# Will this change to a Trainium2 kernel pass its check?

The kernel runs 3 model parts in a row (switch, bloom560, glmedge) on the 8 cores of one Trainium2 chip. It is written with Tile and Bass and kept as a source tree under src/, which a build step joins into one file. The check builds it, runs it in the instruction-level simulator with the race detector on, and compares the outputs with a reference. The source before the change passes.

## The change

~~~diff
--- a/src/bloom560/load.py
+++ b/src/bloom560/load.py
@@ -1,5 +1,3 @@
-from src.common import columns
-from src.common.kernel import src
 def load_qkv(k, zeros):
     st, a, ins = k.stream, k.a, k.ins
     k.pool.wait(k.nc.sync, zeros)
@@ -8,16 +6,6 @@
         st.load(a.wraw2, a.wraw2[:, i, :, :], w[0:768, :].rearrange("(p k) c -> p k c", p=128))
         st.load(a.wext2, a.wext2[0:42, i, :, :], w[768:1020, :].rearrange("(p k) c -> p k c", p=42))
         st.load(a.wext2, a.wext2[42:43, i, 0:4, :], w[1020:1024, :].rearrange("(p k) c -> p k c", p=1))
-    for ext, name in ((a.gx2, "bloom560_g_a"), (a.bx2, "bloom560_b_a")):
-        columns.direct(k, ext, name, 6, first=768, rows=42)
-        st.load(ext, ext[42:43, 0:4], ins[name][1020:1024].rearrange("(p k) -> p k", p=1))
-def load_vectors(k):
-    st, a, ins = k.stream, k.a, k.ins
-    for tile, name in ((a.ga2, "bloom560_g_a"), (a.ba2, "bloom560_b_a")):
-        columns.direct(k, tile, name, 6)
-    for tile, name in ((a.gm2, "bloom560_g_m"), (a.bm2, "bloom560_b_m")):
-        columns.direct(k, tile, name, 8)
-    st.load(a.slope2, a.slope2[:], src(ins["bloom560_slope"], 0, (0, 128), (1, 2)))
 def load_out_projection(k, halves):
     w = k.ins["bloom560_w_o"][:, :].rearrange("(k p) c -> p k c", p=128)
     for h in halves:
--- a/src/bloom560/outproj.py
+++ b/src/bloom560/outproj.py
@@ -1,5 +1,6 @@
 from src.bloom560.config import EPS, KT
 from src.common.arena import BF
+from src.common.columns import eight
 from src.common.kernel import ACTF, ALU
 from src.common.warm import warm
 HALVES = ((0, 512), (512, 1024))
@@ -43,7 +44,7 @@
             last = nc.tensor.transpose(zt[:, i, :], a.z3[:, t::KT], a.ident[:])
         pe.wait(eng, pe(last))
         for i, t in enumerate(tiles):
-            out, g, b = a.h3t[:, t, :], a.gm2f[:, t : t + 1], a.bm2f[:, t : t + 1]
+            out, g, b = a.h3t[:, t, :], eight(a, "bloom560_g_m", t), eight(a, "bloom560_b_m", t)
             if eng is s:
                 ready[t] = act, act(s.activation(out, zt[:, i, :], ACTF.Identity, bias=b, scale=g))
             else:
--- a/src/bloom560/plan.py
+++ b/src/bloom560/plan.py
@@ -17,8 +17,7 @@
     **stack(A0 + 38_944, ("y1b", [1024], BF), ("brow2", [2, 1024], BF), end=A0 + 45_088),
     **stack(
         A0 + 47_136,
-        ("slope2", [2], BF), ("ga2", [6], BF), ("ba2", [6], BF), ("gx2", [6], BF), ("bx2", [6], BF), ("ga2f", [6], F32), ("gx2f", [6], F32),
-        ("gm2", [8], BF), ("bm2", [8], BF), ("gm2f", [8], F32), ("bm2f", [8], F32), ("negm2", [16], F32), ("rec2", [8], F32), ("bias2", [4], F32), ("st2", [4, 6], F32), ("mv2", [2], F32), ("shift2", [1], F32), end=A0 + 48_160,
+        ("colv", [64], F32), ("ba2", [6], BF), ("bx2", [6], BF), ("negm2", [16], F32), ("rec2", [8], F32), ("bias2", [4], F32), ("st2", [4, 6], F32), ("mv2", [2], F32), ("shift2", [1], F32), end=A0 + 48_160,
     ),
 }
 
--- a/src/bloom560/prepare.py
+++ b/src/bloom560/prepare.py
@@ -4,8 +4,7 @@
 from src.common.kernel import ACTF, ALU
 def zero(k):
     a, g = k.a, k.nc.gpsimd
-    for tile in (a.gx2, a.bx2):
-        g.memset(tile[:], 0.0)
+    g.memset(a.six[:, 1024:], 0.0)
     return k.pool(g.memset(a.wext2[:, :, 4:6, :], 0.0))
 def pad(k):
     a, v = k.a, k.nc.vector
@@ -13,32 +12,29 @@
     v.memset(a.qa2[64:128, :], 0.0)
     v.memset(a.qb2[0:64, :], 0.0)
     k.dve(v.memset(a.v2[:, :, :, 64:65], 1.0))
-def alongside(k):
+def alongside(k, columned):
     a, g, v, s, pool, dve, act = k.a, k.nc.gpsimd, k.nc.vector, k.nc.scalar, k.pool, k.dve, k.act
     ints = a.alibi2[:, 1, :].bitcast(a.counti.dtype)
     pool.wait(v, pool(g.iota(ints, pattern=[[1, 1024]], base=-896, channel_multiplier=-1)))
-    dve.wait(v, dve(v.tensor_scalar_mul(a.alibi2[:, 0, :], ints, a.slope2[:, 0:1])))
+    dve.wait(v, columned)
+    dve.wait(s, columned)
+    dve.wait(v, dve(v.tensor_scalar_mul(a.alibi2[:, 0, :], ints, columns.slope(a, 0))))
     yield
-    scaled = dve(v.tensor_scalar_mul(a.alibi2[:, 1, :], ints, a.slope2[:, 1:2]))
+    scaled = dve(v.tensor_scalar_mul(a.alibi2[:, 1, :], ints, columns.slope(a, 1)))
     yield
     dve.wait(g, scaled)
     for h in range(2):
         out = a.alibi2[:, h, :]
         last = g.affine_select(out=out, in_=out, pattern=[[-1, 1024]], compare_op=ALU.is_ge, fill=-BIG, base=896, channel_multiplier=1)
     pool(last)
-    for f, b in ((a.ga2f, a.ga2), (a.gx2f, a.gx2), (a.gm2f, a.gm2)):
-        v.tensor_copy(f[:], b[:])
-    cast = dve(v.tensor_copy(a.bm2f[:], a.bm2[:]))
-    dve.wait(s, cast)
-    dve.wait(v, cast)
     scaled = None
     for t in range(KIN + 1):
         if scaled is not None:
             act.wait(v, scaled)
             out = a.wqkv2[0:43, t - 1, :, :]
-            dve(v.scalar_tensor_tensor(out, a.wext2[0:43, :, t - 1, :], a.gx2f[0:43, t - 1 : t], out, op0=ALU.mult, op1=ALU.add))
+            dve(v.scalar_tensor_tensor(out, a.wext2[0:43, :, t - 1, :], columns.ext(a, "bloom560_g_a", t - 1), out, op0=ALU.mult, op1=ALU.add))
         if t < KIN:
-            scaled = act(s.activation(a.wqkv2[:, t, :, :], a.wraw2[:, :, t, :], ACTF.Copy, scale=a.ga2f[:, t : t + 1]))
+            scaled = act(s.activation(a.wqkv2[:, t, :, :], a.wraw2[:, :, t, :], ACTF.Copy, scale=columns.six(a, "bloom560_g_a", t)))
         yield
 def biases(k):
     nc, a, v, pe, dve = k.nc, k.a, k.nc.vector, k.pe, k.dve
--- a/src/bloom560/sections.py
+++ b/src/bloom560/sections.py
@@ -42,10 +42,9 @@
     with section(
         k, "bloom_mlp",
         pe="ps zeros ones brow2 ident y0b got2 wo2 z3 h3t hid2 y1b " + " ".join(f"wd2_{i}" for i in range(8)),
-        act="ps zeros mv2 shift2 z3 h3t gm2f bm2f hid2 cols r3 gate3",
-        dve="g3 g3f w3u",
+        act="ps zeros mv2 shift2 z3 h3t hid2 cols r3 gate3",
+        dve="w3u colv",
     ):
-        gain = glm_load.load_gain(k)
         touch(k, pe="wo2 wu2_0 wu2_3 wu2_6 wu2_2 wu2_7 wd2_0 wd2_1", act="hid2", dve="z3 h3t")
         rest(k, "mix2")
         late = load.load_down(k, range(5, 8))
@@ -53,7 +52,7 @@
         warm(k, 2, 4)
         ticks = outproj.project(k)
         k.pe.wait(nc.sync, ticks[-1])
-        loaded = glm_load.load_gate_up(k) | {"g": gain}
+        loaded = glm_load.load_gate_up(k)
         ready = outproj.norm(k, ticks)
         glm_front.own_rows(k)
         finished(k, k.dve, "own3")
@@ -66,11 +65,11 @@
         fold.multiply("gate")
         finished(k, k.act, "w3g")
         fold.multiply("up")
-        finished(k, k.act, "g3f", "w3u")
+        finished(k, k.act, "w3u")
         fold.add("gate", range(8))
         done = mlp.down(k, gelu, late)
         warm(k, 3, 10)
         glm_front.scale(k, glm_front.round_rows(k, done, lambda: fold.add("up", range(4))))
-        finished(k, k.dve, *"ps st2 mv2 shift2 z3 h3t gm2f bm2f junk3 r3 strip3 w3g z4".split())
+        finished(k, k.dve, *"ps st2 mv2 shift2 z3 h3t junk3 r3 strip3 w3g z4".split())
         fold.add("up", range(4, 8))
 
--- a/src/common/columns.py
+++ b/src/common/columns.py
@@ -1,15 +1,53 @@
 from src.common.arena import BF
+SIXES, EIGHTS = ("bloom560_g_a", "bloom560_b_a", "switch_g_m"), ("bloom560_g_m", "bloom560_b_m", "glmedge_g_m", "glmedge_g_m")
+EXT, EIGHT, SLOPE = 18, 30, 62
 QUADS, ROWS = "bloom560_b_up", ("bloom560_b_q", "bloom560_b_k", "bloom560_b_v")
 AT = {QUADS: 0} | {name: 32 + i for i, name in enumerate(ROWS)}
 NT = 32 + len(ROWS)
-def direct(k, tile, name, n, first=0, rows=128):
-    vec = k.ins[name][:]
-    return k.stream.load(tile, tile[0:rows, 0:n], vec[first : first + rows * n].rearrange("(p c) -> p c", c=n))
-def load_turned(k):
-    a, st, ins = k.a, k.stream, k.ins
+def load_gain(k):
+    return k.stream.load(k.a.garow, k.a.garow[0:1, :], k.ins["switch_g_a"][:].unsqueeze(0))
+def turn_gain(k, out):
+    for i in range(6):
+        last = k.nc.tensor.matmul(out[:, i : i + 1], k.a.garow[0:1, i::6], k.a.ident[0:1, 0:1], start=True, stop=True)
+    return k.pe(last)
+def load_rows(k):
+    a, st, ins, got = k.a, k.stream, k.ins, []
+    for i, name in enumerate(SIXES):
+        vec = ins[name][:]
+        got.append(st.load(a.six, a.six[i : i + 1, 0 : vec.shape[0]], vec.unsqueeze(0)))
+    for i, name in enumerate(EIGHTS[:2]):
+        got.append(st.load(a.eight, a.eight[i : i + 1, :], ins[name][:].unsqueeze(0)))
+    got.append(st.load(a.eight, a.eight[2:4, :], ins["glmedge_g_m"][:].rearrange("(h f) -> h f", h=2)))
+    got.append(st.load(a.sloperow, a.sloperow[0:1, :], ins["bloom560_slope"][:].unsqueeze(0)))
     for i, name in enumerate(ROWS):
         st.load(a.vrows, a.vrows[i : i + 1, :], ins[name][:].unsqueeze(0))
     st.load(a.vquads, a.vquads[0:8, :], ins[QUADS][:].rearrange("(c f) -> c f", c=8))
+    return got
+def columns(k, out):
+    a, nc, v, ident = k.a, k.nc, k.nc.vector, k.a.ident
+    put = lambda at, rows, x, m=128: nc.tensor.matmul(out[0:m, at : at + rows], x, ident[0:rows, 0:rows], start=True, stop=True)
+    for i in range(6):
+        put(3 * i, 3, a.six[0:3, i:768:6])
+        put(EXT + 2 * i, 2, a.six[0:2, 768 + i : 768 + i + 6 * 42 + 1 : 6], 43)
+    for i in range(8):
+        put(EIGHT + 4 * i, 4, a.eight[0:4, i::8])
+    k.pe.wait(v, k.pe(nc.tensor.matmul(out[:, SLOPE : SLOPE + 2], a.ones[0:1, :], a.sloperow[0:1, :], start=True, stop=True)))
+    v.tensor_copy(a.colv[:, 0:EXT], out[:, 0:EXT])
+    v.tensor_copy(a.colv[0:43, EXT:EIGHT], out[0:43, EXT:EIGHT])
+    v.tensor_copy(a.ba2[:], out[:, 1:EXT:3])
+    v.tensor_copy(a.bx2[0:43, :], out[0:43, EXT + 1 : EIGHT : 2])
+    return k.dve(v.tensor_copy(a.colv[:, EIGHT:], out[:, EIGHT : SLOPE + 2]))
+def six(a, name, i):
+    at = 3 * i + SIXES.index(name)
+    return a.colv[:, at : at + 1]
+def ext(a, name, i):
+    at = EXT + 2 * i + SIXES.index(name)
+    return a.colv[0:43, at : at + 1]
+def eight(a, name, i, half=0):
+    at = EIGHT + 4 * i + EIGHTS.index(name) + half
+    return a.colv[:, at : at + 1]
+def slope(a, head):
+    return a.colv[:, SLOPE + head : SLOPE + head + 1]
 def turn(k, out):
     a, t, n, out = k.a, k.nc.tensor, len(ROWS), out.bitcast(BF)
     for i in range(4):
--- a/src/common/constants.py
+++ b/src/common/constants.py
@@ -1,12 +1,11 @@
-import concourse.bass as bass
-from src.common.arena import BF, C0, F32, stack
+from src.common.arena import BF, C0, F32, I32, stack
 from src.common.columns import NT
 from src.common.kernel import ALU
 PLAN = stack(
     C0,
     ("vrows", [128], BF), ("vquads", [512], BF),
     ("cols", [NT], F32),
-    ("ga1", [6], BF), ("gm1", [6], BF), ("ga1f", [6], F32), ("gm1f", [6], F32),
+    ("ga1f", [6], F32), ("index", [1], I32), ("sloperow", [2], BF),
     ("ident", [128], BF),
     ("flip", [128], BF),
     ("below", [128], BF),
@@ -14,22 +13,28 @@
     ("ones", [128], BF),
     ("zeros", [512], BF),
     ("same16", [16], BF),
-    ("side", [4], F32),
-    ("sides", [2], F32),
+    ("side", [2], F32),
 )
-ALL = "side ident flip below blocks ones zeros count pos16 counti"
+ALL = "side ident flip below blocks ones zeros count pos16 counti row16 same16 owner"
 def ramp(k, tile, fill, compare, pattern, base=0, step=1):
     return k.nc.gpsimd.affine_select(out=tile, in_=tile, pattern=pattern, compare_op=compare, fill=fill, base=base, channel_multiplier=step)
 def begin(k):
     a, g, pool = k.a, k.nc.gpsimd, k.pool
+    numbers(k, pool(g.iota(a.counti[:, 252:253], pattern=[[0, 1]], base=0, channel_multiplier=1)))
     g.memset(a.zeros[:], 0.0)
     g.memset(a.side[:], 1.0)
     pool.wait(g, pool(g.memset(a.ident[:], 0.0)))
     ramp(k, a.ident[:], 1.0, ALU.not_equal, [[-1, 128]])
-    for i in range(3):
-        base, step = (-64, 1) if i == 1 else (63, -1)
+    for i in range(2):
+        base, step = (-64, 1) if i else (63, -1)
         last = ramp(k, a.side[:, i : i + 1], 0.0, ALU.is_ge, [[0, 1]], base=base, step=step)
     return pool(last)
+def numbers(k, counted):
+    a, v, dve = k.a, k.nc.vector, k.dve
+    k.pool.wait(v, counted)
+    v.tensor_scalar(a.counti[:, 253:254], a.counti[:, 252:253], 15, None, op0=ALU.bitwise_and)
+    dve.wait(v, dve(v.tensor_scalar(a.counti[:, 254:255], a.counti[:, 252:253], 2, 7, op0=ALU.logical_shift_right, op1=ALU.bitwise_and)))
+    dve(v.tensor_copy(a.row16[:, 0:2], a.counti[:, 253:255]))
 def build(k):
     a, g, pool = k.a, k.nc.gpsimd, k.pool
     for tile in (a.flip, a.below, a.blocks):
@@ -44,14 +49,7 @@
     pool.wait(g, pool(g.tensor_copy(a.count[:], a.counti[:])))
     pool.wait(g, pool(g.iota(a.counti[:, 0:32], pattern=[[16, 2], [1, 16]], base=0, channel_multiplier=0)))
     pool.wait(g, pool(g.tensor_copy(a.pos16[:].rearrange("p a j -> p (a j)"), a.counti[:, 0:32])))
-    return pool(g.iota(a.counti[:, 0:1], pattern=[[0, 1]], base=0, channel_multiplier=1))
-def sides(k, early):
-    k.pool.wait(k.nc.vector, early)
-    return k.dve(k.nc.vector.tensor_copy(k.a.sides[:], k.a.side[:, bass.ds(k.half, 2)]))
-def build_rows(k):
-    a, v, dve = k.a, k.nc.vector, k.dve
-    dve.wait(v, dve(v.tensor_scalar(a.counti[:, 0:1], a.counti[:, 0:1], 15, None, op0=ALU.bitwise_and)))
-    dve.wait(v, dve(v.tensor_copy(a.row16[:, 0:1], a.counti[:, 0:1])))
-    v.tensor_scalar(a.same16[:], a.count[:, 0:16], a.row16[:, 0:1], None, op0=ALU.is_equal)
-    return dve(v.tensor_scalar(a.row16[:, 1:2], a.row16[:, 0:1], 16.0, None, op0=ALU.add))
+    g.tensor_scalar(a.same16[:], a.count[:, 0:16], a.row16[:, 0:1], None, op0=ALU.is_equal)
+    pool.wait(g, pool(g.tensor_scalar(a.owner[:], a.count[:, 0:8].unsqueeze(2).broadcast_to([128, 8, 16]), a.row16[:, 1:2], None, op0=ALU.is_equal)))
+    return pool(g.tensor_scalar(a.row16[:, 1:2], a.row16[:, 0:1], 16.0, None, op0=ALU.add))
 
--- a/src/common/kernel.py
+++ b/src/common/kernel.py
@@ -1,5 +1,6 @@
 import concourse.bass as bass
 from concourse import mybir
+from src.common.arena import I32
 from src.common.order import Counter
 from src.common.stream import Stream
 ALU, ACTF, AX = mybir.AluOpType, mybir.ActivationFunctionType, mybir.AxisListType
@@ -11,14 +12,11 @@
         self.stream = Stream(tc)
         self.pool, self.pe = Counter(tc, "pool", nc.gpsimd), Counter(tc, "pe", nc.tensor)
         self.act, self.dve = Counter(tc, "act", nc.scalar), Counter(tc, "dve", nc.vector)
-        self.pid = nc.vector.partition_id()
-        self.half = self.pid % 2
-        self.half_t = nc.tensor.partition_id() % 2
-    def find_half(self):
-        self.half_s = self.nc.scalar.partition_id() % 2
-    def find_index(self):
-        self.pid_sp = self.nc.sync.partition_id()
-        self.half_sp = self.pid_sp % 2
+    def load_index(self):
+        return self.stream.load(self.a.index, self.a.index[0:1, 0:1], self.nc.partition_id_tensor[0:1, 0:1].bitcast(I32))
+    def find(self, engine, ticket):
+        engine.wait_ge(*ticket)
+        return engine.value_load(self.a.index[0:1, 0:1], min_val=0, max_val=7)
 def src(ap, offset, *dims):
     return bass.AP(ap, offset, [list(d) for d in dims])
 def chain(nc, out, pairs):
--- a/src/glmedge/load.py
+++ b/src/glmedge/load.py
@@ -1,6 +1,3 @@
-def load_gain(k):
-    st, a, g = k.stream, k.a, k.ins["glmedge_g_m"]
-    return [st.load(a.g3, a.g3[:, h, :], g[1024 * h : 1024 * h + 1024].rearrange("(p k) -> p k", p=128)) for h in range(2)]
 def load_gate_up(k):
     st, a, got = k.stream, k.a, {}
     for name, tile in (("gate", a.w3g), ("up", a.w3u)):
--- a/src/glmedge/mlp.py
+++ b/src/glmedge/mlp.py
@@ -1,4 +1,5 @@
 from src.common.arena import BF
+from src.common.columns import eight
 from src.common.kernel import ACTF, ALU
 from src.common.order import finished
 from src.common.stream import landed
@@ -7,14 +8,11 @@
 class Fold:
     def __init__(self, k, loaded):
         self.k, self.loaded, self.ticks = k, loaded, {}
-        landed(k.nc.vector, *loaded["g"])
-        self.gain = k.dve(k.nc.vector.tensor_copy(k.a.g3f[:], k.a.g3[:]))
     def multiply(self, name):
         k, s = self.k, self.k.nc.scalar
-        k.dve.wait(s, self.gain)
         landed(s, self.loaded[name][0])
         w = k.a.w3g if name == "gate" else k.a.w3u
-        self.ticks[name] = [k.act(s.activation(w[:, 0, t, :], w[:, 0, t, :], ACTF.Copy, scale=k.a.g3f[:, 0, t : t + 1])) for t in range(KT)]
+        self.ticks[name] = [k.act(s.activation(w[:, 0, t, :], w[:, 0, t, :], ACTF.Copy, scale=eight(k.a, "glmedge_g_m", t))) for t in range(KT)]
     def add(self, name, tiles):
         k, v = self.k, self.k.nc.vector
         if 0 in tiles:
@@ -22,7 +20,7 @@
         w = k.a.w3g if name == "gate" else k.a.w3u
         for t in tiles:
             k.act.wait(v, self.ticks[name][t])
-            last = v.scalar_tensor_tensor(w[:, 0, t, :], w[:, 1, t, :], k.a.g3f[:, 1, t : t + 1], w[:, 0, t, :], op0=ALU.mult, op1=ALU.add)
+            last = v.scalar_tensor_tensor(w[:, 0, t, :], w[:, 1, t, :], eight(k.a, "glmedge_g_m", t, 1), w[:, 0, t, :], op0=ALU.mult, op1=ALU.add)
         k.dve(last)
 def turn(k):
     nc, a, act = k.nc, k.a, k.act
--- a/src/glmedge/plan.py
+++ b/src/glmedge/plan.py
@@ -9,7 +9,7 @@
     **stack(A0 + 45_088, ("x4n", [1024], BF)),
     **stack(
         A0 + 38_400,
-        ("own3", [128], BF), ("r3", [2], F32), ("g3", [2, 8], BF), ("g3f", [2, 8], F32),
+        ("own3", [128], BF), ("r3", [2], F32),
         end=A0 + 38_944,
     ),
     **stack(A0 + 48_160, ("strip3", [240], BF)),
--- a/src/schedule.py
+++ b/src/schedule.py
@@ -13,8 +13,8 @@
         exchange(k, [(a.got1[:], a.mix1[:])], rearrange=HEADS)
         switch.dispatch(k)
         exchange(k, [(a.sent_in[:], a.sent[:])], rearrange=ROWS, sizes=dict(j=16))
+        switch.expert(k)
         flag = read_flag(k)
-        switch.expert(k)
         exchange(k, [(a.back_in[:], a.back[:])], rearrange=ROWS, sizes=dict(j=16))
         fallback(k, flag)
         bloom.begin(k)
--- a/src/switch/experts.py
+++ b/src/switch/experts.py
@@ -1,3 +1,4 @@
+from src.common.columns import six
 from src.common.kernel import ACTF, ALU, chain
 from src.switch.config import FT, KT, SLOTS
 from src.switch.outproj import WIDE
@@ -12,7 +13,7 @@
         eng, c = (nc.scalar, k.act) if on_act else (nc.vector, k.dve)
         pe.wait(eng, pe(last))
         for t in tiles:
-            scale = a.gm1f[:, t : t + 1]
+            scale = six(a, "switch_g_m", t)
             ins = nc.scalar.activation(a.hc[:, t, :], outs[t], ACTF.Copy, scale=scale) if on_act else nc.vector.tensor_scalar_mul(a.hc[:, t, :], outs[t], scale)
             ticks.append((c, c(ins)))
     return ticks
--- a/src/switch/fallback.py
+++ b/src/switch/fallback.py
@@ -1,5 +1,6 @@
 import concourse.bass as bass
 from src.common.arena import BF
+from src.common.columns import six
 from src.common.kernel import ACTF, ALU, chain
 from src.switch.config import E, FT, KT
 from src.switch.outproj import WIDE
@@ -9,7 +10,7 @@
     for t in range(KT):
         nc.tensor.transpose(turned[:, 128 * t : 128 * t + 128], a.h1[:, t::KT], a.ident[:])
     for t in range(KT):
-        nc.vector.tensor_scalar_mul(a.ft[:, t, :], turned[:, 128 * t : 128 * t + 128], a.gm1f[:, t : t + 1])
+        nc.vector.tensor_scalar_mul(a.ft[:, t, :], turned[:, 128 * t : 128 * t + 128], six(a, "switch_g_m", t))
     nc.vector.memset(a.facc[:], 0.0)
 def part(k, e, m):
     nc, a, ins, out = k.nc, k.a, k.ins, k.a.bank(3)
@@ -21,7 +22,7 @@
         chain(nc, out[:, 128 * i : 128 * i + 128], ((a.fw[:, i, t, :], a.ft[:, t, :]) for t in range(KT)))
     nc.scalar.activation(a.frelu[:], out[:, 0:128], ACTF.Relu)
     nc.vector.tensor_tensor(a.fhid[:], a.frelu[:], out[:, 128:256], op=ALU.mult)
-    nc.vector.tensor_copy(a.fgate[:], a.gownf[:, bass.ds(e, 1)])
+    nc.vector.tensor_copy(a.fgate[:], a.gown[:, bass.ds(e, 1)])
     for lo, hi in WIDE:
         y = a.ps[:, 2048 + lo : 2048 + hi]
         nc.tensor.matmul(y, a.fhid[:], a.fd[:, lo:hi], start=True, stop=True)
--- a/src/switch/front.py
+++ b/src/switch/front.py
@@ -3,11 +3,9 @@
 from src.common.norm import mean_square
 from src.switch.config import D, EPS, KT
 TURNED = (0, 4, 5)
-def load_x(k, j):
-    half, i = j // 2, 2 * (j % 2)
-    x = k.ins["switch_x"][512 * half : 512 * half + 512, :].rearrange("(p i) f -> p i f", i=4)
-    ticket = k.stream.load(k.a.x1all, k.a.x1all[:, 2 * j : 2 * j + 2, :], x[:, i : i + 2, :])
-    return {2 * j: ticket, 2 * j + 1: ticket}
+def load_x(k, n):
+    x = k.ins["switch_x"][512 * n : 512 * n + 512, :].rearrange("(p i) f -> p i f", i=4)
+    return dict.fromkeys(range(4 * n, 4 * n + 4), k.stream.load(k.a.x1all, k.a.x1all[:, 4 * n : 4 * n + 4, :], x))
 class Tokens:
     def __init__(self, k, got):
         self.k, self.got, self.ticks = k, got, {}
--- a/src/switch/plan.py
+++ b/src/switch/plan.py
@@ -4,7 +4,7 @@
 N0 = WU2 + 37_376
 PLAN = {
     **stack(E0, ("w_e_gate", [6, 1536], BF), ("w_e_up", [6, 1536], BF), ("w_e_down", [12, 768], BF), end=WU2),
-    **stack(N0, ("w_raw", [3, 6, 192], BF)),
+    **stack(N0, ("w_raw", [3, 6, 192], BF), ("six", [1032], BF), ("eight", [1024], BF), end=N0 + 11_520),
     **stack(N0 + 11_520, ("wo1", [8, 768], BF), end=WU2 + 65_536),
     **stack(WU2 + 28_672, ("xo", [768], BF)),
     **stack(WU2 + 30_720, ("bias_a", [1920], BF), ("bias_b", [1408], BF), end=N0),
@@ -19,6 +19,7 @@
         ("sent_in", [2, 768], BF), ("back_in", [2, 768], BF),
     ),
     **stack(WU2 + 21_504, ("junk_v", [768], BF), ("junk_s", [768], BF)),
+    **stack(WU2 + 16_384, ("garow", [768], BF)),
     **stack(
         A0,
         ("h1", [768], BF), ("sent", [2, 768], BF), ("hc", [6, SLOTS], BF), ("hid1", [12, 192], BF), ("eo", [2, 768], BF),
@@ -40,7 +41,7 @@
     ("pos16", [2, 16], F32),
     ("row16", [2], F32),
     ("counti", [256], I32),
-    ("gown", [8], BF), ("gownf", [8], F32), ("gall", [8, 8], BF), ("mown", [8], BF), ("mall", [8, 8], BF), ("sums", [8], F32), ("mine", [8], BF), ("core", [1], F32), ("owner", [8, 16], BF), ("split", [8, 8], BF),
+    ("gown", [8], BF), ("gall", [8, 8], BF), ("mown", [8], BF), ("mall", [8, 8], BF), ("sums", [8], F32), ("mine", [8], BF), ("owner", [8, 16], BF), ("split", [8, 8], BF),
     ("rank", [8], F32), ("val", [2, 2], F32), ("nrow", [2], F32), ("nrowb", [2], BF), ("cnt", [64], F32), ("selg", [2, 128], BF), ("ncmax", [12], F32), ("flag", [2], I32), end=WU2 + 65_536,
 )
 
--- a/src/switch/qkv.py
+++ b/src/switch/qkv.py
@@ -7,11 +7,17 @@
 def tiles(half, back=False):
     x = half.rearrange("p (t u) -> p t u", t=4)
     return (x[:, :, ::-1] if back else x).rearrange("p t (q i) -> p t q i", i=4)
-def load_w(k, names):
+def load_w(k):
     a, ins = k.a, k.ins
-    return {m: k.stream.load(a.w_raw, a.w_raw[:, m, :, :], ins[f"switch_w_{'qkv'[m]}"][:, :].rearrange("(p k) c -> p k c", p=128)) for m in names}
+    return {m: k.stream.load(a.w_raw, a.w_raw[:, m, :, :], ins[f"switch_w_{'qkv'[m]}"][:, :].rearrange("(p k) c -> p k c", p=128)) for m in (K, Q, V)}
+def own_first(k, got, half):
+    g, w, ticks = k.nc.gpsimd, k.a.w_raw, {}
+    for m in (K, Q, V):
+        g.wait_ge(*got[m])
+        ticks[m] = k.pool(g.tensor_copy(w[:, m, :, 0:64], w[:, m, :, bass.ds(half * 128, 64)]))
+    return ticks
 def heads(k, m, t):
-    return k.a.w_raw[:, m, t, bass.ds(k.half_t * 64, 128)]
+    return k.a.w_raw[:, m, t, 0:128]
 def project(k, m, n, tokens):
     nc, a = k.nc, k.a
     for t in range(KT):
@@ -31,9 +37,9 @@
 def own(k, n, ready):
     cols = slice(512 * n, 512 * n + 512)
     ready[0].wait(k.nc.vector, ready[1])
-    return k.dve(k.nc.vector.tensor_scalar_mul(k.a.qa1[:, cols], k.a.qf1[:, cols], k.a.sides[:, 0:1]))
+    return k.dve(k.nc.vector.tensor_scalar_mul(k.a.qa1[:, cols], k.a.qf1[:, cols], k.a.side[:, 0:1]))
 def shared(k):
-    return k.dve(k.nc.vector.tensor_scalar_mul(k.a.qb1[:], k.a.qf1[:, bass.ds(k.half * 512, 512)], k.a.sides[:, 1:2]))
+    return k.dve(k.nc.vector.tensor_scalar_mul(k.a.qb1[:], k.a.qf1[:, bass.ds(k.half * 512, 512)], k.a.side[:, 1:2]))
 VALUES = (2, 5)
 def project_v(k, n, tokens, parts):
     nc, a = k.nc, k.a
@@ -47,8 +53,5 @@
     a, s = k.a, k.nc.scalar
     k.pe.wait(s, projected)
     k.pool.wait(s, ones)
-    v = a.bank(VALUES[n]).rearrange("p (i c) -> p i c", i=4)
-    for head, at in ((0, k.half_s * 64), (1, 64 - k.half_s * 64)):
-        last = s.copy(a.v1[:, 4 * n : 4 * n + 4, head, 0:64], v[:, :, bass.ds(at, 64)])
-    return k.act(last)
+    return k.act(s.copy(a.v1[:, 4 * n : 4 * n + 4, :, 0:64], a.bank(VALUES[n]).rearrange("p (i h c) -> p i h c", i=4, h=2)))
 
--- a/src/switch/route.py
+++ b/src/switch/route.py
@@ -10,14 +10,10 @@
 def masks(k):
     nc, a, v, dve, ps = k.nc, k.a, k.nc.vector, k.dve, k.a.bank(7)
     warm(k, 6, 1)
-    v.tensor_copy(a.gownf[:], a.gown[:])
-    v.tensor_scalar(a.mall[:], a.gall[:], 0.0, None, op0=ALU.not_equal)
-    dve.wait(v, dve(v.tensor_scalar(a.counti[:, 1:2], a.counti[:, 0:1], 2, 7, op0=ALU.logical_shift_right, op1=ALU.bitwise_and)))
-    v.tensor_copy(a.core[:], a.counti[:, 1:2])
     v.tensor_scalar(a.mown[:], a.gown[:], 0.0, None, op0=ALU.not_equal)
+    dve.wait(v, dve(v.tensor_scalar(a.mall[:], a.gall[:], 0.0, None, op0=ALU.not_equal)))
     dve.wait(v, dve(v.tensor_reduce(a.sums[:], a.mall[:].rearrange("p i c -> p c i"), axis=AX.X, op=ALU.add)))
     v.tensor_copy(a.mine[:, 0:1], a.sums[:, bass.ds(k.pid, 1)])
-    dve.wait(v, dve(v.tensor_scalar(a.owner[:], a.count[:, 0:8].unsqueeze(2).broadcast_to([128, 8, 16]), a.core[:], None, op0=ALU.is_equal)))
     dve.wait(nc.tensor, dve(v.tensor_tensor(a.split[:], a.owner[:, :, 0:8], a.sums[:].unsqueeze(1).broadcast_to([128, 8, 8]), op=ALU.mult)))
     nc.tensor.matmul(ps[:, 0:8], a.below[:], a.mown[:], start=True, stop=True)
     nc.tensor.matmul(ps[:, 16:17], a.owner[:].rearrange("p d j -> p (d j)"), a.mine[:, 0:1], start=True, stop=True)
@@ -39,8 +35,7 @@
         last = v.tensor_tensor(sel, wide(a.rank[:]), pos, op=ALU.is_equal)
     dve(last)
     pe.wait(v, before)
-    v.tensor_copy(a.nrow[:, 1:2], ps[:, 17:18])
-    overflow(k)
+    dve(v.tensor_copy(a.nrow[:, 1:2], ps[:, 17:18]))
 def gated(k):
     a, v = k.a, k.nc.vector
     for h in range(2):
@@ -59,6 +54,7 @@
 def overflow(k):
     a, v, dve = k.a, k.nc.vector, k.dve
     one = lambda i: a.ncmax[0:1, i : i + 1]
+    dve.wait(v, dve.n)
     v.tensor_reduce(one(9), a.cnt[0:1, :], axis=AX.X, op=ALU.max)
     dve.wait(v, dve(v.tensor_reduce(a.ncmax[0:1, 0:8], a.cnt[0:1, :].rearrange("p (r c) -> p c r", c=8), axis=AX.X, op=ALU.add)))
     dve.wait(v, dve(v.tensor_reduce(one(8), a.ncmax[0:1, 0:8], axis=AX.X, op=ALU.max)))
@@ -66,6 +62,7 @@
     dve.wait(v, dve(v.tensor_scalar(one(9), one(9), float(WINDOW), None, op0=ALU.is_gt)))
     dve.wait(v, dve(v.tensor_tensor(one(10), one(8), one(9), op=ALU.max)))
     dve(v.tensor_copy(a.flag[0:1, 0:1], one(10)))
+    yield
 def turn(k, ready):
     nc, a, v = k.nc, k.a, k.nc.vector
     bank = a.bank(7, dtype=BF)
--- a/src/switch/sections.py
+++ b/src/switch/sections.py
@@ -1,51 +1,52 @@
+from itertools import chain
 from src.bloom560 import load as bloom_load
 from src.bloom560 import prepare
 from src.common import columns, constants
 from src.common.norm import LN_EXP
 from src.common.order import finished, section
-from src.common.stream import landed, rest, resume
+from src.common.stream import rest, resume
 from src.common.warm import touch, warm
 from src.switch import attention, experts, front, load, outproj, qkv, route
 def attend(k):
     nc, a = k.nc, k.a
     with section(
         k, "switch_attention",
-        pe="ps ident zeros x1all h1t w_raw qa1 qb1 k1 p1 pt1 v1 nat1 flip",
+        pe="ps ident zeros garow x1all h1t w_raw qa1 qb1 k1 p1 pt1 v1 nat1 flip",
         act="ps x1all junk_s r1 ga1f h1t qf1 k1 v1 s1 negm1 p1 pt1 mix1",
-        dve="ps ga1 ga1f x1all junk_v r1 h1t side sides k1 qf1 qa1 qb1 bias_a bias_b s1 negm1 pt1 rec1 nat1 mix1",
-        pool=constants.ALL + " gx2 bx2 wext2 v1 mix1",
+        dve="ps counti row16 ga1f x1all junk_v r1 h1t side k1 qf1 qa1 qb1 bias_a bias_b s1 negm1 pt1 rec1 nat1 mix1",
+        pool=constants.ALL + " w_raw six wext2 v1 mix1",
     ):
         nc.scalar.preload_act_table_set(LN_EXP)
-        k.find_half()
         first = constants.begin(k)
         k.pool.wait(nc.tensor, first)
         warm(k, 3, 10)
-        got_x = front.load_x(k, 0) | front.load_x(k, 1)
-        got_c = columns.direct(k, a.ga1, "switch_g_a", 6)
-        got_x |= front.load_x(k, 2)
-        got_w = qkv.load_w(k, (qkv.K,))
-        got_x |= front.load_x(k, 3)
-        got_w |= qkv.load_w(k, (qkv.Q, qkv.V))
+        got_i = k.load_index()
+        got_x = front.load_x(k, 0)
+        got_g = columns.load_gain(k)
+        got_x |= front.load_x(k, 1)
+        got_w = qkv.load_w(k)
+        k.pid, k.pid_sp = k.find(nc.vector, got_i), k.find(nc.sync, got_i)
+        k.half, k.half_s, k.half_sp = k.pid % 2, k.find(nc.scalar, got_i) % 2, k.pid_sp % 2
+        got_w = qkv.own_first(k, got_w, k.find(nc.gpsimd, got_i) % 2)
         x = front.Tokens(k, got_x)
-        sides = constants.sides(k, first)
         for i in range(4):
             x.square(i)
             if i % 2:
                 x.rstd(i // 2)
-        nc.vector.wait_ge(*got_c)
-        gain = k.dve(nc.vector.tensor_copy(a.ga1f[:], a.ga1[:]))
+        nc.tensor.wait_ge(*got_g)
+        k.pe.wait(nc.vector, columns.turn_gain(k, a.bank(1)))
+        gain = k.dve(nc.vector.tensor_copy(a.ga1f[:], a.bank(1)[:, 0:6]))
         k.dve.wait(nc.scalar, gain)
         for i in range(4):
             x.scale(i)
             if i % 2:
                 x.turn(i // 2)
-        k.find_index()
         got_b = load.load_bias(k)
         load.load_out_projection(k)
         load.load_own_tokens(k)
         route.load_gates(k)
-        columns.direct(k, a.gm1, "switch_g_m", 6)
         load.load_expert(k, "gate")
+        got_v = columns.load_rows(k)
         load.load_expert(k, "up")
         x.square(4)
         k.dve.wait(nc.vector, gain)
@@ -54,9 +55,9 @@
         x.rstd(2)
         x.out(0, 0)
         x.out(0, 2)
-        landed(nc.tensor, got_w[qkv.K])
+        k.pool.wait(nc.tensor, got_w[qkv.K])
         first_k = qkv.project(k, qkv.K, 0, x)
-        landed(nc.tensor, got_w[qkv.Q])
+        k.pool.wait(nc.tensor, got_w[qkv.Q])
         first_q = qkv.project(k, qkv.Q, 0, x)
         x.square(6)
         x.square(7)
@@ -70,18 +71,16 @@
         late = constants.build(k)
         zeros = k.pool(nc.gpsimd.memset(a.mix1[:], 0.0))
         bloom_load.load_qkv(k, prepare.zero(k))
-        bloom_load.load_vectors(k)
-        columns.load_turned(k)
         bloom_load.load_up(k, (0,))
         keys = [qkv.keys(k, 0, first_k, on_act=True)]
         for b in range(3):
             x.out(1, b)
-        landed(nc.tensor, got_w[qkv.V])
+        k.pool.wait(nc.tensor, got_w[qkv.V])
         keys[0][0].wait(nc.tensor, keys[0][1])
         qkv.project_v(k, 0, x, range(2))
         second_k = qkv.project(k, qkv.K, 1, x)
         queries = qkv.queries(k, 0, first_q, on_act=True)
-        k.dve.wait(nc.vector, sides)
+        k.pool.wait(nc.vector, first)
         own = qkv.own(k, 0, queries)
         first_v = qkv.project_v(k, 0, x, range(2, 4))
         keys.append(qkv.keys(k, 1, second_k, on_act=True))
@@ -98,44 +97,43 @@
         k, "switch_dispatch",
         pe="ps ident selg compact xo got1 wo1 sel h1 zeros below mown owner mine ones split blocks nrowb",
         act="ps zeros junk_s rr h1",
-        dve="ps gown gownf mown rank sel pos16 selg gall mall sums mine core owner split nrow nrowb cnt ncmax row16 same16 counti gm1 gm1f val compact count comb expand h1 rr",
+        dve="ps gown mown rank sel pos16 selg gall mall sums mine owner split nrow nrowb cnt row16 val compact count comb expand h1 rr",
     ):
         rest(k, "mix1")
         bloom_load.load_up(k, (1,))
         bloom_load.load_out_projection(k, (0,))
         route.masks(k)
         route.sender(k)
-        finished(k, k.dve, "flag")
         outproj.begin(k)
         touch(k, pe="wo1", act="sent", dve="h1", bank=6, spare=5)
         warm(k, 6, 2)
-        constants.build_rows(k)
-        route.gated(k)
-        k.dve(k.nc.vector.tensor_copy(a.gm1f[:], a.gm1[:]))
-        ready = route.receiver(k)
         outproj.select(k, outproj.project(k))
         finished(k, k.act, "sent")
         finished(k, k.dve, "sent")
         resume(k)
-        route.turn(k, ready)
-        warm(k, 6, 8)
+        warm(k, 6, 10)
+        route.gated(k)
+        route.turn(k, route.receiver(k))
 def expert(k):
     nc, a = k.nc, k.a
     with section(
         k, "switch_experts",
-        pe="ps sent_in compact hc w_e_gate w_e_up hid1 w_e_down expand eo zeros",
-        act="ps zeros gm1f hc relu1 eo back wraw2 ga2f wqkv2",
-        dve="ps gm1f hc relu1 hid1 eo back alibi2 slope2 ga2 gx2 gm2 bm2 ga2f gx2f gm2f bm2f wqkv2 wext2",
+        pe="ps six eight sloperow ones ident sent_in compact hc w_e_gate w_e_up hid1 w_e_down expand eo zeros",
+        act="ps zeros colv hc relu1 eo back wraw2 wqkv2",
+        dve="ps colv ba2 bx2 cnt ncmax flag hc relu1 hid1 eo back alibi2 wqkv2 wext2",
         pool="hid1 alibi2",
     ):
         touch(k, pe="compact", act="hc relu1", dve="hid1", spare=5)
-        warm(k, 6, 5)
+        columned = columns.columns(k, a.bank(7))
+        warm(k, 6, 2)
         tail = k.pool(nc.gpsimd.memset(a.hid1[:, :, experts.SLOTS :], 0.0))
         got_down = load.load_expert(k, "down")
         bloom_load.load_out_projection(k, (1,))
-        bloom_load.load_up(k, (3, 4, 5, 6))
+        bloom_load.load_up(k, (3, 4))
+        k.pe.wait(nc.sync, k.pe.n)
+        bloom_load.load_up(k, (5, 6))
         ready = experts.compaction(k)
-        aside = prepare.alongside(k)
+        aside = chain(prepare.alongside(k, columned), route.overflow(k))
         hid = experts.gate_up(k, ready, aside)
         for _ in aside:
             pass
~~~

## Review

The diff turns most of the gain vectors into bank 7 of PSUM early in the experts section and changes src/switch/experts.py at an import and at the scale operand. This read is to show which banks compaction and gate_up use, which engine reads hc scales, and what each of them waits for.

~~~text
$ cat -n src/switch/experts.py | sed -n '1,70p'
1	from src.common.kernel import ACTF, ALU, chain
2	from src.switch.config import FT, KT, SLOTS
3	from src.switch.outproj import WIDE
4	def compaction(k):
5	    nc, a, pe = k.nc, k.a, k.pe
6	    ticks = []
7	    for bank, tiles in ((2, (0, 1)), (3, (2, 3)), (4, (4,)), (7, (5,))):
8	        outs = {t: a.bank(bank)[:, 256 * (t % 2) : 256 * (t % 2) + SLOTS] for t in tiles}
9	        for t in tiles:
10	            last = chain(nc, outs[t], ((a.sent_in[:, h, t::KT], a.compact[:, h, 0:SLOTS]) for h in range(2)))
11	        on_act = bank in (2, 4)
12	        eng, c = (nc.scalar, k.act) if on_act else (nc.vector, k.dve)
13	        pe.wait(eng, pe(last))
14	        for t in tiles:
15	            scale = a.gm1f[:, t : t + 1]
16	            ins = nc.scalar.activation(a.hc[:, t, :], outs[t], ACTF.Copy, scale=scale) if on_act else nc.vector.tensor_scalar_mul(a.hc[:, t, :], outs[t], scale)
17	            ticks.append((c, c(ins)))
18	    return ticks
19	def gate_up(k, ready, aside):
20	    nc, a, pe, dve, v, s = k.nc, k.a, k.pe, k.dve, k.nc.vector, k.nc.scalar
21	    ticks = []
22	    def arriving():
23	        for t, (c, tick) in enumerate(ready):
24	            c.wait(nc.tensor, tick)
25	            yield a.w_e_gate[:, t, 0::FT], a.hc[:, t, :]
26	    for m in range(FT):
27	        out, cols = a.bank((6, 5, 4, 7)[m % 4]), slice(m, None, FT)
28	        if m >= 4:
29	            dve.wait(nc.tensor, ticks[m - 4])
30	        if m:
31	            chain(nc, out[:, 0:SLOTS], ((a.w_e_gate[:, t, cols], a.hc[:, t, :]) for t in range(KT)))
32	        else:
33	            for t, (w, x) in enumerate(arriving()):
34	                nc.tensor.matmul(out[:, 0:SLOTS], w, x, start=t == 0, stop=t == KT - 1)
35	        tick = pe(chain(nc, out[:, 256 : 256 + SLOTS], ((a.w_e_up[:, t, cols], a.hc[:, t, :]) for t in range(KT))))
36	        pe.wait(s, tick)
37	        if m >= 2:
38	            dve.wait(s, ticks[m - 2])
39	        k.act.wait(v, k.act(s.activation(a.relu1[:, m % 2, :], out[:, 0:SLOTS], ACTF.Relu)))
40	        ticks.append(dve(v.tensor_tensor(a.hid1[:, m, 0:SLOTS], a.relu1[:, m % 2, :], out[:, 256 : 256 + SLOTS], op=ALU.mult)))
41	        next(aside, None)
42	    return ticks
43	def down(k, hid, zeros, got):
44	    nc, a, pe = k.nc, k.a, k.pe
45	    k.pool.wait(nc.tensor, zeros)
46	    done = []
47	    for (lo, hi), low, high in zip(WIDE, (2, 3), (4, 7)):
48	        first, second = a.bank(low)[:, 0 : hi - lo], a.bank(high)[:, 0 : hi - lo]
49	        for m in range(FT):
50	            k.dve.wait(nc.tensor, hid[m])
51	            if lo == 0 and m % 4 == 0:
52	                nc.tensor.wait_ge(*got[m // 4])
53	            last = nc.tensor.matmul(first, a.hid1[:, m, 0:128], a.w_e_down[:, m, lo:hi], start=m == 0, stop=m == FT - 1)
54	        pe.wait(nc.scalar, pe(last))
55	        done.append((k.act, k.act(nc.scalar.copy(a.eo[:, 0, lo:hi], first))))
56	        for m in range(FT):
57	            part = second[64 * (m % 2) : 64 * (m % 2) + 64, :]
58	            last = nc.tensor.matmul(part, a.hid1[:, m, 128:192], a.w_e_down[:, m, lo:hi], start=m < 2, stop=m >= FT - 2)
59	        pe.wait(nc.vector, pe(last))
60	        done.append((k.dve, k.dve(nc.vector.tensor_copy(a.eo[:, 1, lo:hi], second))))
61	    return done
62	def expand(k, hid, done):
63	    nc, a, pe, dve = k.nc, k.a, k.pe, k.dve
64	    dve.wait(nc.tensor, hid[FT - 1])
65	    for (lo, hi), ready, banks in zip(WIDE, (done[:2], done[2:]), ((5, 6), (3, 3))):
66	        for c, tick in ready:
67	            c.wait(nc.tensor, tick)
68	        for h in range(2):
69	            out = a.bank(banks[h])[:, (hi - lo) * h * (lo > 0) : (hi - lo) * (h * (lo > 0) + 1)]
70	            last = chain(nc, out, ((a.expand[:, s, h, :], a.eo[:, s, lo:hi]) for s in range(2)))
~~~

Compaction, lines 5 to 17, puts scale reads on Scalar for banks 2 and 4 and on Vector for banks 3 and 7, each after the PE wait of line 13. In the diff, columned is awaited by Scalar inside alongside, whose generator first runs at line 41. Does src/common/order.py, named in the diff's imports, give section, Counter or finished any ordering between engines inside one section?

~~~text
$ cat -n src/common/order.py | sed -n '1,80p'
1	from contextlib import contextmanager
2	class Counter:
3	    def __init__(self, tc, name, engine):
4	        self.sem, self.engine, self.n = tc.alloc_semaphore(name), engine, 0
5	        self.seen = {}
6	    def __call__(self, ins, by=1):
7	        ins.then_inc(self.sem, by)
8	        self.n += by
9	        return self.n
10	    def wait(self, engine, tick):
11	        if tick > self.seen.get(engine, 0):
12	            engine.wait_ge(self.sem, tick)
13	            self.seen[engine] = tick
14	    def reset(self):
15	        self.n, self.seen = 0, {}
16	def finished(k, counter, *names):
17	    k.early.setdefault((counter.sem, counter.n), []).extend(getattr(k.a, x)[:] for x in names)
18	@contextmanager
19	def section(k, name, **uses):
20	    counters = dict(pe=k.pe, act=k.act, dve=k.dve, pool=k.pool)
21	    for c in counters.values():
22	        c.reset()
23	    k.stream.reset()
24	    k.early, done = {}, {}
25	    with k.tc.tile_critical(name=name, done=done):
26	        yield
27	        for which, names in uses.items():
28	            c = counters[which]
29	            assert c.n, (name, which)
30	            done.setdefault((c.sem, c.n), []).extend(getattr(k.a, x)[:] for x in names.split())
31	        for key, tensors in (*k.early.items(), *k.stream.done.items()):
32	            done.setdefault(key, []).extend(tensors)
~~~

Nothing in order.py lines 16 to 32 issues a wait between engines inside a section; there such a wait comes from Counter.wait (lines 10 to 13) or a direct wait_ge, and counts restart per section. Open hazards: Scalar or Vector reading colv before the copies end, PE rewriting bank 7, colv placement. From line 10, which places in src make any engine wait on the dve count?

~~~text
$ grep -rnE 'dve\.wait\(|landed\(s|ready\[0\]\.wait|c\.wait\(' src
src/bloom560/sections.py:35:        k.dve.wait(k.nc.sync, biases)
src/bloom560/front.py:13:    dve.wait(s, two)
src/bloom560/front.py:15:    dve.wait(v, two)
src/bloom560/front.py:18:    dve.wait(v, dve(v.bn_stats(out=a.st2[:, 2, :], in_=a.y0b[:, 512:768])))
src/bloom560/front.py:19:    dve.wait(s, dve(v.bn_aggr(out=a.mv2[:], in_=a.st2[:, 0:4, :])))
src/bloom560/front.py:23:    dve.wait(nc.tensor, dve(v.tensor_scalar(a.z2[:], a.y0b[:], a.mv2[:, 0:1], a.mv2[:, 1:2], op0=ALU.subtract, op1=ALU.mult)))
src/bloom560/outproj.py:28:    dve.wait(v, dve(last))
src/bloom560/outproj.py:29:    dve.wait(s, dve(v.bn_aggr(out=a.mv2[:], in_=a.st2[:, 0:2, :])))
src/bloom560/outproj.py:35:    dve.wait(s, shift)
src/bloom560/outproj.py:37:    dve.wait(nc.tensor, first)
src/bloom560/attention.py:39:    k.dve.wait(k.nc.scalar, biases)
src/bloom560/attention.py:40:    k.dve.wait(k.nc.vector, biases)
src/bloom560/prepare.py:20:    dve.wait(v, dve(v.tensor_scalar_mul(a.alibi2[:, 0, :], ints, a.slope2[:, 0:1])))
src/bloom560/prepare.py:24:    dve.wait(g, scaled)
src/bloom560/prepare.py:32:    dve.wait(s, cast)
src/bloom560/prepare.py:33:    dve.wait(v, cast)
src/bloom560/prepare.py:47:    dve.wait(nc.tensor, cols)
src/bloom560/prepare.py:56:    dve.wait(v, cols)
src/bloom560/prepare.py:58:    dve.wait(v, dve(v.tensor_tensor(a.bias2[:, 0:3], a.bank(7)[:, 0:3], a.cols[:, at : at + 3], op=ALU.add)))
src/switch/experts.py:24:            c.wait(nc.tensor, tick)
src/switch/experts.py:29:            dve.wait(nc.tensor, ticks[m - 4])
src/switch/experts.py:38:            dve.wait(s, ticks[m - 2])
src/switch/experts.py:50:            k.dve.wait(nc.tensor, hid[m])
src/switch/experts.py:64:    dve.wait(nc.tensor, hid[FT - 1])
src/switch/experts.py:67:            c.wait(nc.tensor, tick)
src/switch/sections.py:37:        k.dve.wait(nc.scalar, gain)
src/switch/sections.py:51:        k.dve.wait(nc.vector, gain)
src/switch/sections.py:68:        k.dve.wait(nc.gpsimd, k.dve.n)
src/switch/sections.py:84:        k.dve.wait(nc.vector, sides)
src/switch/route.py:15:    dve.wait(v, dve(v.tensor_scalar(a.counti[:, 1:2], a.counti[:, 0:1], 2, 7, op0=ALU.logical_shift_right, op1=ALU.bitwise_and)))
src/switch/route.py:18:    dve.wait(v, dve(v.tensor_reduce(a.sums[:], a.mall[:].rearrange("p i c -> p c i"), axis=AX.X, op=ALU.add)))
src/switch/route.py:20:    dve.wait(v, dve(v.tensor_scalar(a.owner[:], a.count[:, 0:8].unsqueeze(2).broadcast_to([128, 8, 16]), a.core[:], None, op0=ALU.is_equal)))
src/switch/route.py:21:    dve.wait(nc.tensor, dve(v.tensor_tensor(a.split[:], a.owner[:, :, 0:8], a.sums[:].unsqueeze(1).broadcast_to([128, 8, 8]), op=ALU.mult)))
src/switch/route.py:32:    dve.wait(nc.tensor, ranks)
src/switch/route.py:34:    dve.wait(v, ranks)
src/switch/route.py:35:    dve.wait(v, dve(v.tensor_scalar(a.rank[:], a.rank[:], -1.0, None, op0=ALU.add)))
src/switch/route.py:52:    dve.wait(v, dve.n)
src/switch/route.py:54:    dve.wait(v, dve(v.tensor_scalar(a.val[:, 1, :], a.row16[:], a.nrow[:, 1:2], 1.0, op0=ALU.add, op1=ALU.add)))
src/switch/route.py:55:    dve.wait(v, dve(v.tensor_tensor(a.val[:, 0, :], a.val[:, 0, :], a.val[:, 1, :], op=ALU.mult)))
src/switch/route.py:56:    dve.wait(v, dve(v.tensor_scalar(a.val[:, 0, :], a.val[:, 0, :], -1.0, None, op0=ALU.add)))
(62 lines in all)
~~~

The printed 40 of 62 lines show Scalar waiting on dve in src/switch at experts.py:38 and sections.py:37, none within compaction; 22 lines remain unseen. The order around the experts section in the diff decides the race. What does src/switch/sections.py issue between touch and compaction?

~~~text
$ cat -n src/switch/sections.py | sed -n '94,160p'
94	        attention.Attention(k, x, ones, {0: [*keys, (k.dve, own)], 1: [(k.act, first_v)]}).run()
95	def dispatch(k):
96	    a = k.a
97	    with section(
98	        k, "switch_dispatch",
99	        pe="ps ident selg compact xo got1 wo1 sel h1 zeros below mown owner mine ones split blocks nrowb",
100	        act="ps zeros junk_s rr h1",
101	        dve="ps gown gownf mown rank sel pos16 selg gall mall sums mine core owner split nrow nrowb cnt ncmax row16 same16 counti gm1 gm1f val compact count comb expand h1 rr",
102	    ):
103	        rest(k, "mix1")
104	        bloom_load.load_up(k, (1,))
105	        bloom_load.load_out_projection(k, (0,))
106	        route.masks(k)
107	        route.sender(k)
108	        finished(k, k.dve, "flag")
109	        outproj.begin(k)
110	        touch(k, pe="wo1", act="sent", dve="h1", bank=6, spare=5)
111	        warm(k, 6, 2)
112	        constants.build_rows(k)
113	        route.gated(k)
114	        k.dve(k.nc.vector.tensor_copy(a.gm1f[:], a.gm1[:]))
115	        ready = route.receiver(k)
116	        outproj.select(k, outproj.project(k))
117	        finished(k, k.act, "sent")
118	        finished(k, k.dve, "sent")
119	        resume(k)
120	        route.turn(k, ready)
121	        warm(k, 6, 8)
122	def expert(k):
123	    nc, a = k.nc, k.a
124	    with section(
125	        k, "switch_experts",
126	        pe="ps sent_in compact hc w_e_gate w_e_up hid1 w_e_down expand eo zeros",
127	        act="ps zeros gm1f hc relu1 eo back wraw2 ga2f wqkv2",
128	        dve="ps gm1f hc relu1 hid1 eo back alibi2 slope2 ga2 gx2 gm2 bm2 ga2f gx2f gm2f bm2f wqkv2 wext2",
129	        pool="hid1 alibi2",
130	    ):
131	        touch(k, pe="compact", act="hc relu1", dve="hid1", spare=5)
132	        warm(k, 6, 5)
133	        tail = k.pool(nc.gpsimd.memset(a.hid1[:, :, experts.SLOTS :], 0.0))
134	        got_down = load.load_expert(k, "down")
135	        bloom_load.load_out_projection(k, (1,))
136	        bloom_load.load_up(k, (3, 4, 5, 6))
137	        ready = experts.compaction(k)
138	        aside = prepare.alongside(k)
139	        hid = experts.gate_up(k, ready, aside)
140	        for _ in aside:
141	            pass
142	        experts.expand(k, hid, experts.down(k, hid, tail, got_down))
~~~

The wait_ge call printed in order.py stands in Counter.wait, line 12. The diff leaves touch and warm of src/common/warm.py standing around columns in the experts section. Do touch or warm put a dve wait on Scalar, on Vector or on PE?

~~~text
$ cat -n src/common/warm.py | sed -n '1,60p'
1	from src.common.kernel import ACTF
2	def warm(k, bank, n):
3	    out = k.a.bank(bank) if isinstance(bank, int) else bank
4	    for _ in range(n):
5	        k.nc.tensor.matmul(out, k.a.zeros[:, 0:128], k.a.zeros[:], start=True, stop=True)
6	def touch(k, pe="", act="", dve="", bank=7, spare=6):
7	    nc, column = k.nc, k.a.first_column
8	    for name in pe.split():
9	        nc.tensor.matmul(k.a.bank(bank)[0:1, 0:1], column(name), k.a.zeros[:, 0:1], start=True, stop=True)
10	    for names, eng, c, row in ((act, nc.scalar, k.act, 0), (dve, nc.vector, k.dve, 32)):
11	        cells = [column(name) for name in names.split()] + [k.a.bank(spare)[row : row + 1, 0:1]]
12	        for cell in cells:
13	            rows = slice(0, 128) if cell.shape[0] == 128 else slice(row, row + 1)
14	            last = eng.activation(cell, k.a.zeros[rows, 0:1], ACTF.Copy) if eng is nc.scalar else eng.memset(cell, 0.0)
15	        c.wait(eng, c(last))
16	    return k.dve.n
~~~

Sections.py 131 to 137 and warm.py 2 to 15 put no dve wait on Scalar or PE; touch makes Scalar wait on act and Vector on dve. The diff removes ga1, gm1f, gownf, core, sides, half_t, find_index, slope2, g3f and more. Which lines of src still use those names, I32 or the partition ids?

~~~text
$ grep -rnE '\b(half_t|half_s|half_sp|pid_sp|pid|find_half|find_index|sides|gm1f|ga1|gownf|core|gm2f|bm2f|ga2f|gx2f?|slope2|g3f?|build_rows|load_turned|I32|partition_id)\b' src
src/bloom560/sections.py:45:        act="ps zeros mv2 shift2 z3 h3t gm2f bm2f hid2 cols r3 gate3",
src/bloom560/sections.py:46:        dve="g3 g3f w3u",
src/bloom560/sections.py:69:        finished(k, k.act, "g3f", "w3u")
src/bloom560/sections.py:74:        finished(k, k.dve, *"ps st2 mv2 shift2 z3 h3t gm2f bm2f junk3 r3 strip3 w3g z4".split())
src/bloom560/plan.py:20:        ("slope2", [2], BF), ("ga2", [6], BF), ("ba2", [6], BF), ("gx2", [6], BF), ("bx2", [6], BF), ("ga2f", [6], F32), ("gx2f", [6], F32),
src/bloom560/plan.py:21:        ("gm2", [8], BF), ("bm2", [8], BF), ("gm2f", [8], F32), ("bm2f", [8], F32), ("negm2", [16], F32), ("rec2", [8], F32), ("bias2", [4], F32), ("st2", [4, 6], F32), ("mv2", [2], F32), ("shift2", [1], F32), end=A0 + 48_160,
src/bloom560/outproj.py:46:            out, g, b = a.h3t[:, t, :], a.gm2f[:, t : t + 1], a.bm2f[:, t : t + 1]
src/bloom560/prepare.py:7:    for tile in (a.gx2, a.bx2):
src/bloom560/prepare.py:20:    dve.wait(v, dve(v.tensor_scalar_mul(a.alibi2[:, 0, :], ints, a.slope2[:, 0:1])))
src/bloom560/prepare.py:22:    scaled = dve(v.tensor_scalar_mul(a.alibi2[:, 1, :], ints, a.slope2[:, 1:2]))
src/bloom560/prepare.py:29:    for f, b in ((a.ga2f, a.ga2), (a.gx2f, a.gx2), (a.gm2f, a.gm2)):
src/bloom560/prepare.py:31:    cast = dve(v.tensor_copy(a.bm2f[:], a.bm2[:]))
src/bloom560/prepare.py:39:            dve(v.scalar_tensor_tensor(out, a.wext2[0:43, :, t - 1, :], a.gx2f[0:43, t - 1 : t], out, op0=ALU.mult, op1=ALU.add))
src/bloom560/prepare.py:41:            scaled = act(s.activation(a.wqkv2[:, t, :, :], a.wraw2[:, :, t, :], ACTF.Copy, scale=a.ga2f[:, t : t + 1]))
src/bloom560/load.py:11:    for ext, name in ((a.gx2, "bloom560_g_a"), (a.bx2, "bloom560_b_a")):
src/bloom560/load.py:20:    st.load(a.slope2, a.slope2[:], src(ins["bloom560_slope"], 0, (0, 128), (1, 2)))
src/switch/experts.py:15:            scale = a.gm1f[:, t : t + 1]
src/switch/fallback.py:12:        nc.vector.tensor_scalar_mul(a.ft[:, t, :], turned[:, 128 * t : 128 * t + 128], a.gm1f[:, t : t + 1])
src/switch/fallback.py:24:    nc.vector.tensor_copy(a.fgate[:], a.gownf[:, bass.ds(e, 1)])
src/switch/sections.py:15:        dve="ps ga1 ga1f x1all junk_v r1 h1t side sides k1 qf1 qa1 qb1 bias_a bias_b s1 negm1 pt1 rec1 nat1 mix1",
src/switch/sections.py:16:        pool=constants.ALL + " gx2 bx2 wext2 v1 mix1",
src/switch/sections.py:19:        k.find_half()
src/switch/sections.py:24:        got_c = columns.direct(k, a.ga1, "switch_g_a", 6)
src/switch/sections.py:30:        sides = constants.sides(k, first)
src/switch/sections.py:36:        gain = k.dve(nc.vector.tensor_copy(a.ga1f[:], a.ga1[:]))
src/switch/sections.py:42:        k.find_index()
src/switch/sections.py:74:        columns.load_turned(k)
src/switch/sections.py:84:        k.dve.wait(nc.vector, sides)
src/switch/sections.py:101:        dve="ps gown gownf mown rank sel pos16 selg gall mall sums mine core owner split nrow nrowb cnt ncmax row16 same16 counti gm1 gm1f val compact count comb expand h1 rr",
src/switch/sections.py:112:        constants.build_rows(k)
src/switch/sections.py:114:        k.dve(k.nc.vector.tensor_copy(a.gm1f[:], a.gm1[:]))
src/switch/sections.py:127:        act="ps zeros gm1f hc relu1 eo back wraw2 ga2f wqkv2",
src/switch/sections.py:128:        dve="ps gm1f hc relu1 hid1 eo back alibi2 slope2 ga2 gx2 gm2 bm2 ga2f gx2f gm2f bm2f wqkv2 wext2",
src/switch/route.py:9:    st.load(a.gown, a.gown[:], src(g, k.pid_sp * 256, (2048, 4), (8, 32), (1, 8)))
src/switch/route.py:13:    v.tensor_copy(a.gownf[:], a.gown[:])
src/switch/route.py:16:    v.tensor_copy(a.core[:], a.counti[:, 1:2])
src/switch/route.py:19:    v.tensor_copy(a.mine[:, 0:1], a.sums[:, bass.ds(k.pid, 1)])
src/switch/route.py:20:    dve.wait(v, dve(v.tensor_scalar(a.owner[:], a.count[:, 0:8].unsqueeze(2).broadcast_to([128, 8, 16]), a.core[:], None, op0=ALU.is_equal)))
src/switch/plan.py:1:from src.common.arena import A0, BF, F32, I32, WD2, WU2, stack
src/switch/plan.py:42:    ("counti", [256], I32),
(74 lines in all)
~~~

The printed matches lie on lines that the diff itself changes, in route.py:9 and 19, which keep pid_sp and pid, or in src/switch/plan.py:1 and 42, which keep I32; 34 of 74 lines and the I32 definition were not shown. The diff's st.load and load_expert stand ahead of compaction. On which engines does src/common/stream.py issue loads, and could one make Scalar wait?

~~~text
$ cat -n src/common/stream.py | sed -n '1,60p'
1	RING = 8
2	class Stream:
3	    def __init__(self, tc):
4	        self.queue = tc.nc.sync
5	        self.ring = [tc.alloc_semaphore(f"load{i}") for i in range(RING)]
6	        self.next, self.counts, self.done = 0, [0] * RING, {}
7	    def reset(self):
8	        self.counts, self.done = [0] * RING, {}
9	    def load(self, tensor, out, in_):
10	        i = self.next
11	        self.next = (i + 1) % RING
12	        sem = self.ring[i]
13	        if self.counts[i]:
14	            self.queue.wait_ge(sem, self.counts[i])
15	        self.queue.dma_start(out=out, in_=in_).then_inc(sem, 16)
16	        self.counts[i] += 16
17	        self.done.setdefault((sem, self.counts[i]), []).append(tensor[:])
18	        return sem, self.counts[i]
19	def landed(engine, *tickets):
20	    for sem, count in tickets:
21	        engine.wait_ge(sem, count)
22	def rest(k, name):
23	    k.stream.load(getattr(k.a, name), k.a.first_column(name)[0:1, :], k.ins["bloom560_b_o"][0:1].unsqueeze(0))
24	def resume(k):
25	    k.act.wait(k.stream.queue, k.act.n)
26	    k.dve.wait(k.stream.queue, k.dve.n)
~~~

Stream issues loads on nc.sync and waits there on ring semaphores, lines 4 and 14; landed waits only on the engine passed. Scalar therefore gains no wait in load. One hazard still open is the reading of colv as a scale operand. Where do the docs define how the race detector orders accesses across engines?

~~~text
$ grep -rnE '[Rr]ace.?detect|happens.before|data race|detect_race' docs
(library or docs, not printed)
~~~

The grep over docs pointed to docs/trainium-docs/memories/02-psum.md lines 189 and 206: the detector judges PSUM by bank and quadrant, so a second hazard appears, since compaction's tile 5 rewrites bank 7 that columns gives Vector to copy. What do these lines require for PE writes and Vector reads of different bytes in one bank?

~~~text
$ cat -n docs/trainium-docs/memories/02-psum.md | sed -n '170,225p'
(library or docs, not printed)
~~~

Where Tile does not order PSUM accesses itself, the page asks for semaphores by bank and quadrant between two engines, such as PE writes and Vector reads, even of other columns, so bank 7 is a second open race. The diff also imports chain from itertools into src/switch/sections.py while experts.py takes chain from src/common/kernel.py. Does src/build.py keep such names apart when it joins the files?

~~~text
$ cat -n src/build.py | sed -n '1,80p'
1	"""Joins the modules under src/ into the graded kernel file: python src/build.py [output file].
2	
3	The modules import each other as usual, by full path: "from src.common.arena import place", "from src.common import arena".
4	The walk starts at src/main.py. In the joined file each module's top-level names get the module's path as a prefix, so two
5	modules may use the same name. Not supported: "import *", imports of src modules inside a function, look-ups of a
6	module's names by string (globals(), getattr on a module), assignments to another module's names.
7	"""
8	import ast
9	import json
10	import sys
11	from pathlib import Path
12	
13	SRC = Path(__file__).resolve().parent
14	NAME = (SRC / "NAME").read_text().strip()
15	FUNCS = (ast.FunctionDef, ast.AsyncFunctionDef, ast.Lambda)
16	COMPS = (ast.ListComp, ast.SetComp, ast.DictComp, ast.GeneratorExp)
17	
18	
19	def path_of(module):
20	    return SRC.parent / (module.replace(".", "/") + ".py")
21	
22	
23	def bound(nodes):
24	    """Names that these statements bind in their own scope."""
25	    out, todo = set(), list(nodes)
26	    while todo:
27	        n = todo.pop()
28	        if isinstance(n, (ast.FunctionDef, ast.AsyncFunctionDef, ast.ClassDef)):
29	            out.add(n.name)
30	        elif isinstance(n, (ast.Import, ast.ImportFrom)):
31	            out |= {(a.asname or a.name).split(".")[0] for a in n.names}
32	        elif isinstance(n, COMPS):
33	            todo += [x for x in ast.walk(n) if isinstance(x, ast.NamedExpr)]
34	        elif not isinstance(n, ast.Lambda):
35	            if isinstance(n, ast.Name) and not isinstance(n.ctx, ast.Load):
36	                out.add(n.id)
37	            if isinstance(n, (ast.ExceptHandler, ast.MatchAs, ast.MatchStar)) and n.name:
38	                out.add(n.name)
39	            todo += ast.iter_child_nodes(n)
40	    return out
41	
42	
43	class Module:
44	    def __init__(self, name):
45	        self.name, self.text = name, path_of(name).read_text()
46	        self.tree = ast.parse(self.text, str(path_of(name)))
47	        self.prefix = "" if name == "src.main" else name.removeprefix("src.").replace(".", "_") + "__"
48	        self.names, self.modules, self.drop, self.edits, self.strong, self.futures = {}, {}, [], [], set(), []
49	        for n in ast.walk(self.tree):
50	            ours = isinstance(n, ast.ImportFrom) and (n.level or (n.module or "").split(".")[0] == "src")
51	            ours = ours or isinstance(n, ast.Import) and any(a.name.split(".")[0] == "src" for a in n.names)
52	            if ours and (n not in self.tree.body or getattr(n, "level", 0)):
53	                sys.exit(f"{path_of(name)}:{n.lineno}: import src modules at the top of the file, by full path")
54	            if ours:
55	                self.drop.append(n)
56	                for a in n.names:
57	                    if isinstance(n, ast.Import):
58	                        if not a.asname:
59	                            sys.exit(f"{path_of(name)}:{n.lineno}: write 'import {a.name} as x'")
60	                        self.modules[a.asname] = a.name
61	                    elif path_of(f"{n.module}.{a.name}").exists():
62	                        self.modules[a.asname or a.name] = f"{n.module}.{a.name}"
63	                    else:
64	                        self.names[a.asname or a.name] = (n.module, a.name, n.lineno)
65	            elif isinstance(n, ast.ImportFrom) and n.module == "__future__":
66	                self.drop.append(n)
67	        self.own = bound(n for n in self.tree.body if n not in self.drop)
68	        self.imports = list(dict.fromkeys([m for m, _, _ in self.names.values()] + list(self.modules.values())))
69	
70	    def resolve(self, name, at):
71	        if name in self.own:
72	            return self.name, self.prefix + name
73	        if name not in self.names:
74	            sys.exit(f"{at}: {self.name} has no name {name}")
75	        module, there, line = self.names[name]
76	        return load(module).resolve(there, f"{path_of(self.name)}:{line}")
77	
78	    def edit(self, line, col, old, new):
79	        if new != old:
80	            self.edits.append((line, col, old, new))
~~~

Lines 3 to 5 and 65 to 67 of build.py give each module's top-level names a prefix and count other imports as own names, so the two chains stay apart, likely by renaming. The diff puts colv at A0 + 47,136 and garow, six and eight in WU2 space. Who else does src/switch/plan.py place there?

~~~text
$ cat -n src/switch/plan.py | sed -n '1,50p'
1	from src.common.arena import A0, BF, F32, I32, WD2, WU2, stack
2	from src.switch.config import SLOTS
3	E0 = WD2
4	N0 = WU2 + 37_376
5	PLAN = {
6	    **stack(E0, ("w_e_gate", [6, 1536], BF), ("w_e_up", [6, 1536], BF), ("w_e_down", [12, 768], BF), end=WU2),
7	    **stack(N0, ("w_raw", [3, 6, 192], BF)),
8	    **stack(N0 + 11_520, ("wo1", [8, 768], BF), end=WU2 + 65_536),
9	    **stack(WU2 + 28_672, ("xo", [768], BF)),
10	    **stack(WU2 + 30_720, ("bias_a", [1920], BF), ("bias_b", [1408], BF), end=N0),
11	    **stack(A0, ("x1all", [8, 768], BF), ("h1t", [6, 1024], BF)),
12	    **stack(A0, ("s1", [2, 1024], F32), ("p1", [2, 1024], BF), ("nat1", [4, 64], BF)),
13	    **stack(WU2 + 24_576, ("pt1", [2, 1024], BF)),
14	    **stack(A0 + 45_088, ("qf1", [1024], BF), end=A0 + 48_160),
15	    **stack(A0 + 24_576, ("qa1", [1024], BF), ("k1", [1024], BF), ("v1", [8, 2, 65], BF), ("qb1", [512], BF), ("mix1", [8, 128], BF), ("got1", [8, 128], BF)),
16	    **stack(
17	        A0 + 35_872,
18	        ("sel", [2, 128], BF), ("comb", [2, 128], BF), ("compact", [2, 256], BF), ("expand", [2, 2, 128], BF),
19	        ("sent_in", [2, 768], BF), ("back_in", [2, 768], BF),
20	    ),
21	    **stack(WU2 + 21_504, ("junk_v", [768], BF), ("junk_s", [768], BF)),
22	    **stack(
23	        A0,
24	        ("h1", [768], BF), ("sent", [2, 768], BF), ("hc", [6, SLOTS], BF), ("hid1", [12, 192], BF), ("eo", [2, 768], BF),
25	        ("back", [2, 768], BF), ("relu1", [2, SLOTS], F32), end=A0 + 22_016,
26	    ),
27	    **stack(
28	        A0 + 48_160,
29	        ("r1", [8], F32), ("negm1", [12], F32), ("rec1", [4], F32), ("rr", [2], F32), end=A0 + 48_640,
30	    ),
31	}
32	FALLBACK = stack(
33	    A0 + 18_912,
34	    ("ft", [6, 128], BF), ("facc", [768], F32), ("fw", [2, 6, 128], BF), ("fd", [768], BF), ("frelu", [128], F32),
35	    ("fhid", [128], BF), ("fgate", [1], F32), ("fterm", [2, 768], BF), end=A0 + 35_872,
36	)
37	ROUTE = stack(
38	    WU2 + 61_184,
39	    ("count", [256], F32),
40	    ("pos16", [2, 16], F32),
41	    ("row16", [2], F32),
42	    ("counti", [256], I32),
43	    ("gown", [8], BF), ("gownf", [8], F32), ("gall", [8, 8], BF), ("mown", [8], BF), ("mall", [8, 8], BF), ("sums", [8], F32), ("mine", [8], BF), ("core", [1], F32), ("owner", [8, 16], BF), ("split", [8, 8], BF),
44	    ("rank", [8], F32), ("val", [2, 2], F32), ("nrow", [2], F32), ("nrowb", [2], BF), ("cnt", [64], F32), ("selg", [2, 128], BF), ("ncmax", [12], F32), ("flag", [2], I32), end=WU2 + 65_536,
45	)
~~~

Plan.py ends qf1 at A0 + 45,088 + 1,024*2 = A0 + 47,136, where colv begins, so that pair does not overlap; other files were not checked. Both races need the complete list of dve waits by Scalar and PE, cut off before. Which lines in src make either engine wait on dve or through a variable?

~~~text
$ grep -rnE 'dve\.wait\((s|nc\.scalar|k\.nc\.scalar|nc\.tensor|k\.nc\.tensor|eng|engine),|\b(scalar|s|tensor|eng|engine)\.wait_ge|\b(c|counter|who)\.wait\(|\]\.wait\(' src
src/bloom560/mlp.py:15:                    ready[t][0].wait(nc.tensor, ready[t][1])
src/bloom560/mlp.py:31:                nc.tensor.wait_ge(*late[m // 4])
src/bloom560/front.py:13:    dve.wait(s, two)
src/bloom560/front.py:19:    dve.wait(s, dve(v.bn_aggr(out=a.mv2[:], in_=a.st2[:, 0:4, :])))
src/bloom560/front.py:23:    dve.wait(nc.tensor, dve(v.tensor_scalar(a.z2[:], a.y0b[:], a.mv2[:, 0:1], a.mv2[:, 1:2], op0=ALU.subtract, op1=ALU.mult)))
src/bloom560/outproj.py:29:    dve.wait(s, dve(v.bn_aggr(out=a.mv2[:], in_=a.st2[:, 0:2, :])))
src/bloom560/outproj.py:35:    dve.wait(s, shift)
src/bloom560/outproj.py:37:    dve.wait(nc.tensor, first)
src/bloom560/attention.py:15:                counter.wait(self.k.nc.tensor, tick)
src/bloom560/attention.py:39:    k.dve.wait(k.nc.scalar, biases)
src/bloom560/prepare.py:32:    dve.wait(s, cast)
src/bloom560/prepare.py:47:    dve.wait(nc.tensor, cols)
src/bloom560/qkv.py:12:            counter.wait(nc.tensor, tick)
src/bloom560/qkv.py:36:            counter.wait(nc.tensor, tick)
src/switch/experts.py:24:            c.wait(nc.tensor, tick)
src/switch/experts.py:29:            dve.wait(nc.tensor, ticks[m - 4])
src/switch/experts.py:38:            dve.wait(s, ticks[m - 2])
src/switch/experts.py:50:            k.dve.wait(nc.tensor, hid[m])
src/switch/experts.py:52:                nc.tensor.wait_ge(*got[m // 4])
src/switch/experts.py:64:    dve.wait(nc.tensor, hid[FT - 1])
src/switch/experts.py:67:            c.wait(nc.tensor, tick)
src/switch/sections.py:37:        k.dve.wait(nc.scalar, gain)
src/switch/sections.py:80:        keys[0][0].wait(nc.tensor, keys[0][1])
src/switch/route.py:21:    dve.wait(nc.tensor, dve(v.tensor_tensor(a.split[:], a.owner[:, :, 0:8], a.sums[:].unsqueeze(1).broadcast_to([128, 8, 8]), op=ALU.mult)))
src/switch/route.py:32:    dve.wait(nc.tensor, ranks)
src/switch/route.py:72:    k.dve.wait(nc.tensor, ready)
src/switch/front.py:16:        counter.wait(engine, tick)
src/switch/front.py:20:        eng.wait_ge(*self.got[i])
src/switch/outproj.py:28:    dve.wait(s, first)
src/switch/outproj.py:38:            dve.wait(nc.tensor, wide)
src/switch/attention.py:25:            counter.wait(self.k.nc.tensor, tick)
src/switch/qkv.py:33:    ready[0].wait(k.nc.vector, ready[1])
src/common/warm.py:15:        c.wait(eng, c(last))
src/common/stream.py:21:        engine.wait_ge(sem, count)
src/common/order.py:12:            engine.wait_ge(self.sem, tick)
src/common/softmax.py:21:        counter.wait(engine, tick)
src/glmedge/mlp.py:14:        k.dve.wait(s, self.gain)
src/glmedge/mlp.py:44:                k.dve.wait(nc.tensor, touched)
src/glmedge/mlp.py:67:            k.dve.wait(nc.tensor, hid[m // 4])
src/glmedge/front.py:29:    dve.wait(s, first)
~~~

In experts.py and sections.py, no printed line makes PE or Scalar wait on dve between columns and the compaction instructions in question; the 40 lines came without a cut-off total. Both races stay open. Attention's waits on the index, the fallback and the users of colv in bloom_mlp were not fully checked. Does the detector report the unordered pair in compaction?

## Verdict

1. The change loads gains as rows and, but for switch_g_a (bank 1, to ga1f), turns them on PE into bank 7 in the experts section, where Vector copies them to colv. Compaction now scales by colv, not gm1f.
2. Before, gm1f was cast in switch_dispatch (sections.py:114) and both sections listed it, so the section boundary, order.py:25-32, likely ordered the reads.
3. Now the copies and compaction's reads share one section. Compaction waits only on its own PE tick (experts.py:13). That covers the matmuls, not the copies.
4. Heaviest risk: Scalar reads colv for banks 2 and 4 (experts.py:11-16). The diff's dve.wait(s, columned) stands in alongside, a generator first advanced at experts.py:41, after compaction. touch makes Scalar wait on act and Vector on dve and precedes columns (warm.py:15); loads wait on nc.sync (stream.py:4, 14). Nothing read orders Vector's write before Scalar's read: it should fire.
5. Second: tile 5 goes to bank 7 (experts.py:7) while Vector may still copy columns from it. PE first waits on dve at experts.py:24, later. The columns differ (64 against 256 onward), but 02-psum.md:206 counts bank and quadrant: it should fire too.
6. Closed: colv starts where qf1 ends (plan.py:14); build.py:3-5 prefixes module names, so chain is likely safe.
7. Open: value_load waits in attention and other tenants near colv; both are weighed below steps 4 and 5. The outcome is a data race.

Forecast: data race.

## The check

~~~text
tile_stack_switch_bloom560_glmedge.py: 40 modules, 1773 lines
E   concourse.bass_interp.WorkerRaceCondition: Worker process crashed during simulation: 1 (exit code 1), 2 (exit code 1), 3 (exit code 1), 4 (exit code 1), 5 (exit code 1), 6 (exit code 1), 7 (exit code 1), 8 (exit code 1)
E   Worker 1 raised bass_rust.RaceCondition: Single-core race (core 0)
E   READ(timed_kernel/colv_221) without proper synchronization with prior op WRITE(timed_kernel/colv_221) which is DVE instruction #105, but this READ is only synchronized with DVE instructions through #102.
E   Prior Instruction I-1300 : DVE TensorCopy wait:S[pe]>=66 out=[dt.float32@timed_kernel/colv_221_set:[[64, 128], [1, 18]]] in=[dt.float32@ps_set+3584:[[4096, 128], [1, 18]]]  layer=timed_kernel
E   Current Instruction I-1322 : ACT Activation wait:S[pe]>=67 out=[dt.bfloat16@timed_kernel/hc_142_set:[[1056, 128], [1, 176]]] in=[dt.float32@ps_set+1024:[[4096, 128], [1, 176]], 0, dt.float32@timed_kernel/colv_221_set+2:[[64, 128], [1, 1]], 0] func=ActivationFunctionType.Copy  update:S[act]++1 layer=timed_kernel
E   Prior WRITE AP: PhysicalAccessPattern(ap=[[64, 128], [1, 18]], offset=0, dtype=dt.float32, dynamic_ap_info=None, memref='timed_kernel/colv_221', memsetref='timed_kernel/colv_221_set', shape_register=None, bass_ap=None)
E   Current READ AP: PhysicalAccessPattern(ap=[[64, 128], [1, 1]], offset=2, dtype=dt.float32, dynamic_ap_info=None, memref='timed_kernel/colv_221', memsetref='timed_kernel/colv_221_set', shape_register=None, bass_ap=None)
E   Shadow view of prior WRITE:625
E   Shadow view of current READ:659
E   Prior Instruction Traceback:
E     File "test_sim_stack_switch_bloom560_glmedge.py", line 1161, in test_tile_stack_switch_bloom560_glmedge
E       _rtest()
E     File "test_sim_stack_switch_bloom560_glmedge.py", line 867, in test_tile_stack_switch_bloom560_glmedge
E       _ret = tile_stack_switch_bloom560_glmedge_kernel(tc, ins, outs)
E     File "src/main.py:29, in tile_stack_switch_bloom560_glmedge_kernel
E       schedule__run(k)
E     File "src/schedule.py:16, in schedule__run
E       switch_sections__expert(k)
E     File "src/switch/sections.py:127, in switch_sections__expert
E       columned = common_columns__columns(k, a.bank(7))
E     File "src/common/columns.py:35, in common_columns__columns
E       v.tensor_copy(a.colv[:, 0:common_columns__EXT], out[:, 0:common_columns__EXT])
E   Current Instruction Traceback:
E     File "test_sim_stack_switch_bloom560_glmedge.py", line 1161, in test_tile_stack_switch_bloom560_glmedge
E       _rtest()
E     File "test_sim_stack_switch_bloom560_glmedge.py", line 867, in test_tile_stack_switch_bloom560_glmedge
E       _ret = tile_stack_switch_bloom560_glmedge_kernel(tc, ins, outs)
E     File "src/main.py:29, in tile_stack_switch_bloom560_glmedge_kernel
E       schedule__run(k)
E     File "src/schedule.py:16, in schedule__run
E       switch_sections__expert(k)
E     File "src/switch/sections.py:135, in switch_sections__expert
E       ready = switch_experts__compaction(k)
E     File "src/switch/experts.py:17, in switch_experts__compaction
E       ins = nc.scalar.activation(a.hc[:, t, :], outs[t], common_kernel__ACTF.Copy, scale=scale) if on_act else nc.vector.tensor_scalar_mul(a.hc[:, t, :], outs[t], scale)
E   caused by RuntimeError: in instruction I-1322: OpDebugInfo(OpDebugInfoData { op_name: None, tensorizer_id: None, filename: Some("tile_stack_switch_bloom560_glmedge.py"), lineno: Some(1267), bass_funcname: Some("switch_experts__compaction"), kernel_name: Some("test_tile_stack_switch_bloom560_glmedge:timed_kernel"), 
E   (The other workers' errors are in this exception's `raised`, and on stderr.)
1 failed
~~~

## Finding the cause

The detector names DVE I-1300 writing colv after pe 66 and Scalar I-1322 reading colv at offset 2 after pe 67 alone, from experts.py:17, so the forecast race fired; the bank 7 pair went unprinted. Do the changed lines of compaction carry any wait on columned?

~~~text
$ cat -n src/switch/experts.py | sed -n '1,33p'
1	from src.common.columns import six
2	from src.common.kernel import ACTF, ALU, chain
3	from src.switch.config import FT, KT, SLOTS
4	from src.switch.outproj import WIDE
5	def compaction(k):
6	    nc, a, pe = k.nc, k.a, k.pe
7	    ticks = []
8	    for bank, tiles in ((2, (0, 1)), (3, (2, 3)), (4, (4,)), (7, (5,))):
9	        outs = {t: a.bank(bank)[:, 256 * (t % 2) : 256 * (t % 2) + SLOTS] for t in tiles}
10	        for t in tiles:
11	            last = chain(nc, outs[t], ((a.sent_in[:, h, t::KT], a.compact[:, h, 0:SLOTS]) for h in range(2)))
12	        on_act = bank in (2, 4)
13	        eng, c = (nc.scalar, k.act) if on_act else (nc.vector, k.dve)
14	        pe.wait(eng, pe(last))
15	        for t in tiles:
16	            scale = six(a, "switch_g_m", t)
17	            ins = nc.scalar.activation(a.hc[:, t, :], outs[t], ACTF.Copy, scale=scale) if on_act else nc.vector.tensor_scalar_mul(a.hc[:, t, :], outs[t], scale)
18	            ticks.append((c, c(ins)))
19	    return ticks
20	def gate_up(k, ready, aside):
21	    nc, a, pe, dve, v, s = k.nc, k.a, k.pe, k.dve, k.nc.vector, k.nc.scalar
22	    ticks = []
23	    def arriving():
24	        for t, (c, tick) in enumerate(ready):
25	            c.wait(nc.tensor, tick)
26	            yield a.w_e_gate[:, t, 0::FT], a.hc[:, t, :]
27	    for m in range(FT):
28	        out, cols = a.bank((6, 5, 4, 7)[m % 4]), slice(m, None, FT)
29	        if m >= 4:
30	            dve.wait(nc.tensor, ticks[m - 4])
31	        if m:
32	            chain(nc, out[:, 0:SLOTS], ((a.w_e_gate[:, t, cols], a.hc[:, t, :]) for t in range(KT)))
33	        else:
~~~

The message's second trace passes through sections.py:135, which calls compaction with k alone in the diff. How do the changed lines of the experts section order columns, the loads, compaction and alongside?

~~~text
$ cat -n src/switch/sections.py | sed -n '116,142p'
116	        route.turn(k, route.receiver(k))
117	def expert(k):
118	    nc, a = k.nc, k.a
119	    with section(
120	        k, "switch_experts",
121	        pe="ps six eight sloperow ones ident sent_in compact hc w_e_gate w_e_up hid1 w_e_down expand eo zeros",
122	        act="ps zeros colv hc relu1 eo back wraw2 wqkv2",
123	        dve="ps colv ba2 bx2 cnt ncmax flag hc relu1 hid1 eo back alibi2 wqkv2 wext2",
124	        pool="hid1 alibi2",
125	    ):
126	        touch(k, pe="compact", act="hc relu1", dve="hid1", spare=5)
127	        columned = columns.columns(k, a.bank(7))
128	        warm(k, 6, 2)
129	        tail = k.pool(nc.gpsimd.memset(a.hid1[:, :, experts.SLOTS :], 0.0))
130	        got_down = load.load_expert(k, "down")
131	        bloom_load.load_out_projection(k, (1,))
132	        bloom_load.load_up(k, (3, 4))
133	        k.pe.wait(nc.sync, k.pe.n)
134	        bloom_load.load_up(k, (5, 6))
135	        ready = experts.compaction(k)
136	        aside = chain(prepare.alongside(k, columned), route.overflow(k))
137	        hid = experts.gate_up(k, ready, aside)
138	        for _ in aside:
139	            pass
140	        experts.expand(k, hid, experts.down(k, hid, tail, got_down))
~~~

Lines 5 to 18 of experts.py hold no wait on columned, and sections.py:135 calls compaction without it; alongside, made at line 136, first runs in gate_up. Does one dve wait per consumer, plus one on PE ahead of tile 5 in bank 7, cure the reported pair and the unreported one?

The message names I-1300, the Vector copy of columns 0 to 17 from bank 7 into colv (columns.py:35), and I-1322, Scalar's activation in compaction (experts.py:17), which reads colv offset 2 as its scale. Scalar waits for pe 67 only (experts.py:14), and is synchronized with Vector through #102 while the copy is #105. PE issues columns (sections.py:127) and then compaction (line 135) without waiting for the copies, so its tick proves nothing about them. The change set this off by replacing gm1f with six(...), produced in the same section, and leaving the waits on columned in alongside, which starts only in gate_up. The same missing order lets PE write tile 5 into bank 7 (experts.py:8) while Vector may still read that bank.

~~~diff
--- a/src/switch/experts.py
+++ b/src/switch/experts.py
@@ -2,16 +2,19 @@
 from src.common.kernel import ACTF, ALU, chain
 from src.switch.config import FT, KT, SLOTS
 from src.switch.outproj import WIDE
-def compaction(k):
+def compaction(k, columned):
     nc, a, pe = k.nc, k.a, k.pe
     ticks = []
     for bank, tiles in ((2, (0, 1)), (3, (2, 3)), (4, (4,)), (7, (5,))):
         outs = {t: a.bank(bank)[:, 256 * (t % 2) : 256 * (t % 2) + SLOTS] for t in tiles}
+        if bank == 7:
+            k.dve.wait(nc.tensor, columned)
         for t in tiles:
             last = chain(nc, outs[t], ((a.sent_in[:, h, t::KT], a.compact[:, h, 0:SLOTS]) for h in range(2)))
         on_act = bank in (2, 4)
         eng, c = (nc.scalar, k.act) if on_act else (nc.vector, k.dve)
         pe.wait(eng, pe(last))
+        k.dve.wait(eng, columned)
         for t in tiles:
             scale = six(a, "switch_g_m", t)
             ins = nc.scalar.activation(a.hc[:, t, :], outs[t], ACTF.Copy, scale=scale) if on_act else nc.vector.tensor_scalar_mul(a.hc[:, t, :], outs[t], scale)
--- a/src/switch/sections.py
+++ b/src/switch/sections.py
@@ -132,7 +132,7 @@
         bloom_load.load_up(k, (3, 4))
         k.pe.wait(nc.sync, k.pe.n)
         bloom_load.load_up(k, (5, 6))
-        ready = experts.compaction(k)
+        ready = experts.compaction(k, columned)
         aside = chain(prepare.alongside(k, columned), route.overflow(k))
         hid = experts.gate_up(k, ready, aside)
         for _ in aside:
~~~

The RaceCondition on colv between I-1300 and I-1322 should go away, and no PsumBankConflict should appear on bank 7, because Scalar, Vector and PE each wait for the last copy of columns. The waits form no cycle, since those copies wait only on earlier PE work. The kernel likely passes.

~~~text
tile_stack_switch_bloom560_glmedge.py: 40 modules, 1776 lines
Relative error of output 0 in the simulator: 4.139e-03
Relative error of output 1 in the simulator: 6.875e-03
Relative error of output 2 in the simulator: 7.987e-03
1 passed
~~~

The fix was run again with one part left out at a time (lines of the changed kernel):
- src/switch/experts.py:5: needed; without it: E   TypeError: switch_experts__compaction() takes 1 positional argument but 2 were given
- src/switch/experts.py:10: needed; without it: E   concourse.bass_interp.WorkerRaceCondition: Worker process crashed during simulation: 1 (exit code 1), 2 (exit code 1), 3 (exit code 1), 4 (exit code 1), 5 (exit code 1), 6 (exit code 1), 7 (exit c
- src/switch/experts.py:15: needed; without it: E   concourse.bass_interp.WorkerRaceCondition: Worker process crashed during simulation: 1 (exit code 1), 2 (exit code 1), 3 (exit code 1), 4 (exit code 1), 5 (exit code 1), 6 (exit code 1), 7 (exit c
- src/switch/sections.py:135: needed; without it: E   TypeError: switch_experts__compaction() missing 1 required positional argument: 'columned'

## Why

The change makes Vector copy turned gains from bank 7 into colv inside the experts section, where compaction in src/switch/experts.py reads them as scales. Scalar's activation waited on pe 67 alone, and PE issued compaction's matmuls without waiting for those copies; the waits on columned stood in alongside, first advanced in gate_up. The check raised RaceCondition on colv: I-1300 writes as DVE #105, and I-1322 reads, synchronized with DVE only through #102. With waits on columned before the scale reads and PE's tile 5, the kernel passed. Leaving out either wait raised WorkerRaceCondition, but the printed text ends before the pair, so the runs do not isolate what each cures. Compaction's scale reads held with gains cast in an earlier section or with waits on the copies' dve tick; with its PE tick alone, Scalar's read raced.

Read before the verdict: src/switch/experts.py:1-70, src/common/order.py:1-80, src/switch/sections.py:94-160, src/common/warm.py:1-60, src/common/stream.py:1-60, docs/trainium-docs/memories/02-psum.md:170-225, src/build.py:1-80, src/switch/plan.py:1-50.
